# Will this change to a Trainium2 kernel pass its check?

The kernel runs 3 model parts in a row (pe, gru, lumina) on the 8 cores of one Trainium2 chip. It is written with Tile and Bass and kept as a source tree under src/, which a build step joins into one file. The check builds it, runs it in the instruction-level simulator with the race detector on, and compares the outputs with a reference. The source before the change passes.

## The change

~~~diff
--- a/src/lumina/mod.py
+++ b/src/lumina/mod.py
@@ -7,7 +7,7 @@
 def product(nc, a, t, k, s, stream, tk):
     pe = nc.tensor
     stream.need(pe, tk["cond"])
-    s.ct.up(pe.transpose(a.bank_bf(3, 12), t["lvrow"][:, :], k.ident[0:12, 0:12]))
+    s.ct.up(pe.transpose(a.bank_bf(2, 12), t["lvrow"][:, :], k.ident[0:12, 0:12]))
     s.cs.wait(pe, 1)
     for ch in range(c.K):
         stream.need(pe, tk["w_mod"][ch // 4])
@@ -16,7 +16,7 @@
     s.md.up(last)
 def silu(nc, a, t, s):
     s.ct.wait(nc.scalar, 1)
-    s.cs.up(nc.scalar.activation(t["condb"][:, :], a.bank_bf(3, 12), AF.Silu))
+    s.cs.up(nc.scalar.activation(t["condb"][:, :], a.bank_bf(2, 12), AF.Silu))
 def add_bias(nc, a, t, s, stream, tk):
     s.md.wait(nc.vector, 1)
     for n in range(3):
--- a/src/pe/back.py
+++ b/src/pe/back.py
@@ -3,10 +3,11 @@
 from src.pe import ln_m, load, mlp, proj
 def section(tc, a, t, k, ins, stream, tk):
     nc = tc.nc
-    s = sems(tc, "pb", "bb pp px ct cs md mv pj xa st ag fi fm fo ve rs hr tr h2 xm up ge dn fy y fin")
+    s = sems(tc, "pb", "vt vec bb pp px ct cs md mv pj xa st ag fi fm fo ve rs hr tr h2 xm up ge dn fy y fin")
     done = {}
     a.used.clear()
     with tc.tile_critical(name="pe_back", done=done):
+        ln_m.vectors(nc, a, t, k, s, stream, tk)
         mod.product(nc, a, t, k, s, stream, tk)
         proj.project(nc, a, t, s, "g")
         proj.project(nc, a, t, s, "e")
@@ -22,6 +23,7 @@
         for i in range(mlp.M):
             last = mlp.down_e(nc, a, t, i)
         s.dn.up(last)
+        ln_m.store_vectors(nc, a, t, s)
         mod.silu(nc, a, t, s)
         for own in "ge":
             ln_m.store(nc, a, t, s, nc.scalar, own)
--- a/src/pe/front.py
+++ b/src/pe/front.py
@@ -3,9 +3,9 @@
 from src.lumina import load as l_load
 from src.pe import attention, ln_a, load, proj, qkv
 from src.pe import config as c
-PE = "H12 T0 H2 T1 H2 X T2 H1 B T3 H1 C K0 T4 Q0 T5 k0 V0 T6 q0 V1 T7 K1 T8 Q1 T9 k1 V2 q1 V3 K2 Q2 k2 V4 q2"
-ACT = "T0 W T1 D T2 T3 C K0 T4 Q0 T5 V0 T6 V1 T7 K1 T8 Q1 T9 V2 V3 K2 Q2 V4"
-DVE = "A S0 G0 S1 N0 G1 S2 N1 W G2 X S3 N2 B G3 S4 N3 G4 S5 N4 G5 S6 N5 G6 k0 S7 N6 G7 q0 S8 N7 G8 S9 N8 G9 N9 k1 q1 k2 q2"
+PE = "H12 T0 H2 T1 H1 C T2 H1 T3 B K0 T4 Q0 T5 k0 V0 T6 q0 V1 T7 K1 T8 Q1 T9 k1 V2 q1 V3 K2 Q2 k2 V4 q2"
+ACT = "T0 D T1 W T2 C T3 B K0 T4 Q0 T5 V0 T6 V1 T7 K1 T8 Q1 T9 V2 V3 K2 Q2 V4"
+DVE = "S0 G0 S1 N0 G1 S2 N1 G2 A S3 N2 G3 W S4 N3 G4 S5 N4 G5 S6 N5 G6 S7 N6 G7 S8 N7 G8 k0 S9 N8 G9 q0 N9 k1 q1 k2 q2"
 UNIT = {"K": lambda g: 2 * g, "Q": lambda g: 2 * g + 1}
 def steps(order):
     for step in order.split():
@@ -26,8 +26,6 @@
                 ln_a.transpose(nc, a, t, k, s, i)
             elif op == "H":
                 warm(nc, a, t, i)
-            elif op == "X":
-                ln_a.vectors(nc, a, t, k, s, stream, tk)
             elif op == "B":
                 ln_a.biases(nc, a, t, s, stream, tk)
             elif op == "C":
@@ -45,6 +43,8 @@
                 ln_a.scale_weights(nc, t, s, stream, tk, nc.scalar, range(4))
             elif op == "T":
                 ln_a.evacuate(nc, a, t, s, i)
+            elif op == "B":
+                ln_a.store_biases(nc, a, t, s, stream, tk)
             elif op == "C":
                 qkv.table_copies(nc, a, t, s)
             elif op == "V":
@@ -62,10 +62,6 @@
                 ln_a.scale_weights(nc, t, s, stream, tk, nc.vector, range(4, 8))
             elif op == "A":
                 ln_a.gain(nc, t, s, stream, tk)
-            elif op == "X":
-                ln_a.store_vectors(nc, a, t, s)
-            elif op == "B":
-                ln_a.store_biases(nc, a, t, s)
             else:
                 qkv.combine(nc, a, t, s, UNIT[op.upper()](i))
         attention.programs(nc, a, t, k, s)
--- a/src/pe/ln_a.py
+++ b/src/pe/ln_a.py
@@ -4,39 +4,34 @@
 AF = mybir.ActivationFunctionType
 ALU = mybir.AluOpType
 def gain(nc, t, s, stream, tk):
-    for ticket in tk["gb"]:
-        stream.need(nc.vector, ticket)
-    s.vec.up(nc.vector.tensor_copy(t["vec"][:, 50:58], t["gb_a"][:, 0, :]))
-def vectors(nc, a, t, k, s, stream, tk):
-    for ticket in tk["vec"]:
-        stream.need(nc.tensor, ticket)
-    s.vt.up(nc.tensor.transpose(a.bank_bf(7, 64)[:, 0:50], t["vrow"][:, :], k.ident[0:50, 0:50]))
-def store_vectors(nc, a, t, s):
-    s.vt.wait(nc.vector, 1)
-    s.vec.up(nc.vector.tensor_copy(t["vec"][:, 0:50], a.bank_bf(7, 64)[:, 0:50]))
+    stream.need(nc.vector, tk["gb"][0])
+    s.vec.up(nc.vector.tensor_copy(t["gain"][:, :], t["gb_a"][:, 0, :]))
 def biases(nc, a, t, s, stream, tk):
     pe = nc.tensor
-    for ticket in tk["gb"] + tk["w"] + [tk["bv"]]:
+    for ticket in [tk["gb"][1]] + tk["w"] + [tk["bv"]]:
         stream.need(pe, ticket)
+    s.cs.wait(pe, 2)
     b_a = t["gb_a"][:, 1, :]
     for m in range(2):
         for ch in range(c.K):
-            pe.matmul(a.bank(6, 1, at=m), lhsT=t["wraw"][:, m, ch, :], rhs=b_a[:, ch : ch + 1], start=ch == 0, stop=ch == c.K - 1)
-    row = a.bank(6, 128, rows=slice(0, 1), at=64)
+            pe.matmul(a.bank(7, 1, at=m), lhsT=t["wraw"][:, m, ch, :], rhs=b_a[:, ch : ch + 1], start=ch == 0, stop=ch == c.K - 1)
+    row = a.bank(7, 128, rows=slice(0, 1), at=64)
     for ch in range(c.K):
         pe.matmul(row, lhsT=b_a[:, ch : ch + 1], rhs=t["wraw"][:, 2, ch, :], start=ch == 0, stop=False)
     s.bm.up(pe.matmul(row, lhsT=t["ones"][0:1, 0:1], rhs=t["bvraw"][:, :], start=False, stop=True))
-def store_biases(nc, a, t, s):
-    s.bm.wait(nc.vector, 1)
-    s.vec.wait(nc.vector, 2)
-    s.be.up(nc.vector.tensor_tensor(out=t["beff"][:, 0:2], in0=a.bank(6, 2), in1=t["vec"][:, 0:2], op=ALU.add))
-    s.be.up(nc.vector.tensor_copy(t["bvrow"][:, :], a.bank(6, 128, rows=slice(0, 1), at=64)))
+def store_biases(nc, a, t, s, stream, tk):
+    for ticket in tk["bqk"]:
+        stream.need(nc.scalar, ticket)
+    s.bm.wait(nc.scalar, 1)
+    for m in range(2):
+        s.be.up(nc.scalar.activation(t["beff"][:, m : m + 1], a.bank(7, 1, at=m), AF.Identity, bias=t["bqk"][:, m : m + 1]))
+    s.be.up(nc.scalar.copy(t["bvrow"][:, :], a.bank(7, 128, rows=slice(0, 1), at=64)))
 def scale_weights(nc, t, s, stream, tk, eng, chunks):
     s.vec.wait(eng, 1)
     for ticket in tk["w"]:
         stream.need(eng, ticket)
     for ch in chunks:
-        out, w, g = t["wqkv"][:, :, ch, :], t["wraw"][:, :, ch, :], t["vec"][:, 50 + ch : 51 + ch]
+        out, w, g = t["wqkv"][:, :, ch, :], t["wraw"][:, :, ch, :], t["gain"][:, ch : ch + 1]
         if eng is nc.scalar:
             s.ws.up(eng.activation(out, w, AF.Copy, scale=g))
         else:
@@ -54,12 +49,12 @@
     s.rs.up(norm.rstd(nc, t["mv"][:, i, 1:2], t["rs"][:, i : i + 1], k.mhalf[:, 0:1], c.EPS, s.ve))
 def normalize(nc, t, s, i):
     s.rs.wait(nc.vector, i + 1)
-    s.tr.wait(nc.vector, i - 1)
-    s.hr.up(norm.normalize(nc, t["hrow"][:, i % 2, :], t["x"][:, i, :], t["mv"][:, i, 0:1], t["rs"][:, i : i + 1]))
+    s.tr.wait(nc.vector, i - 2)
+    s.hr.up(norm.normalize(nc, t[f"hrow{i % 3}"][:, :], t["x"][:, i, :], t["mv"][:, i, 0:1], t["rs"][:, i : i + 1]))
 def transpose(nc, a, t, k, s, i):
     s.hr.wait(nc.tensor, i + 1)
     s.ht.wait(nc.tensor, i - 1)
-    ps, h = a.bank_bf(i % 2), t["hrow"][:, i % 2, :]
+    ps, h = a.bank_bf(i % 2), t[f"hrow{i % 3}"]
     for ch in range(c.K):
         last = nc.tensor.transpose(ps[:, 128 * ch : 128 * ch + 128], h[:, ch :: c.K], k.ident)
     s.tr.up(last)
--- a/src/pe/ln_m.py
+++ b/src/pe/ln_m.py
@@ -5,6 +5,13 @@
 AF = mybir.ActivationFunctionType
 ALU = mybir.AluOpType
 SLOT = {"g": 10, "e": 11}
+def vectors(nc, a, t, k, s, stream, tk):
+    for ticket in tk["vec"]:
+        stream.need(nc.tensor, ticket)
+    s.vt.up(nc.tensor.transpose(a.bank_bf(3, 48, at=64), t["vrow"][:, :], k.ident[0:48, 0:48]))
+def store_vectors(nc, a, t, s):
+    s.vt.wait(nc.scalar, 1)
+    s.vec.up(nc.scalar.copy(t["vec"][:, :], a.bank_bf(3, 48, at=64)))
 def mv(t, own):
     return t["mv"][0 : OWN[own], SLOT[own], :]
 def rs(t, own):
@@ -54,13 +61,14 @@
             if j % 2:
                 s.tr.up(last)
 def scale(nc, t, s, eng, ch, out, ps):
-    g, b = t["vec"][:, 2 + ch : 3 + ch], t["vec"][:, 10 + ch : 11 + ch]
+    g, b = t["vec"][:, ch : ch + 1], t["vec"][:, 8 + ch : 9 + ch]
     if eng is nc.scalar:
         s.h2.up(eng.activation(out, ps, AF.Identity, bias=b, scale=g))
     else:
         s.h2.up(eng.tensor_scalar(out, ps, g, b, ALU.mult, ALU.add))
 def store(nc, a, t, s, eng, own):
     on_act = eng is nc.scalar
+    s.vec.wait(eng, 1)
     if own == "g":
         s.tr.wait(eng, 2 if on_act else 1)
         for ch in range(5, 8) if on_act else range(5):
--- a/src/pe/load.py
+++ b/src/pe/load.py
@@ -1,7 +1,7 @@
 from concourse import bass
 from src.common import rope
 from src.pe import config as c
-VECS = (("pe_b_q", 0, 1), ("pe_b_k", 1, 1), ("pe_g_m", 2, 8), ("pe_b_m", 10, 8), ("pe_b_up", 18, 32))
+VECS = (("pe_g_m", 0, 8), ("pe_b_m", 8, 8), ("pe_b_up", 16, 32))
 BC = ("pe_ls_a", "pe_b_o", "pe_ls_m", "pe_b_down")
 def first(nc, t, ins, stream):
     k = {}
@@ -9,12 +9,12 @@
     x = ins["pe_x"].rearrange("(n p) d -> p n d", p=128)
     for i in range(c.TILES):
         k["x", i] = stream.load(sp, t["x"][:, i, :], x[:, i, :])
-        if i == 1:
+        if i == 3:
             k["w"] = [stream.load(sp, t["wraw"][:, m, :, :], ins[name].rearrange("(p j) n -> p j n", j=8)) for m, name in enumerate(("pe_w_q", "pe_w_k", "pe_w_v"))]
+    k["cs"] = [x for j, name in enumerate(("pe_cos", "pe_sin")) for x in rope.load(stream, act, ins[name], t["csrow"], j, ((0, 4), (512, 4), (1024, 2)))]
     k["gb"] = [stream.load(act, t["gb_a"][:, j, :], ins[name].rearrange("(p j) -> p j", j=8)) for j, name in enumerate(("pe_g_a", "pe_b_a"))]
-    k["cs"] = [x for j, name in enumerate(("pe_cos", "pe_sin")) for x in rope.load(stream, act, ins[name], t["csrow"], j, ((0, 4), (512, 4), (1024, 2)))]
+    k["bqk"] = [stream.load(act, t["bqk"][:, j : j + 1], ins[name].rearrange("(p o) -> p o", o=1)) for j, name in enumerate(("pe_b_q", "pe_b_k"))]
     k["bv"] = stream.load(act, t["bvraw"][:, :], ins["pe_b_v"][:].partition_broadcast(1))
-    k["vec"] = [stream.load(act, t["vrow"][row : row + n, :], ins[name].rearrange("(c p) -> c p", p=128)) for name, row, n in VECS]
     return k
 def own_rows(nc, t, ins, pid):
     g = ins["pe_x"][c.FIRST :, :].rearrange("(t s) d -> t s d", t=c.STEPS)
@@ -24,8 +24,9 @@
         nc.sync.dma_start(out=t["xo_e"][64 * n : 64 * n + 64, :], in_=ins["pe_x"][bass.ds(pid * 64, 64), 512 * n : 512 * n + 512])
 def second(nc, t, ins, stream, tk):
     k = {}
-    for ticket in tk["w"] + tk["cs"] + tk["vec"]:
+    for ticket in tk["w"] + tk["cs"] + tk["gb"] + tk["bqk"] + [tk["bv"]]:
         stream.need(nc.sync, ticket)
+    k["vec"] = [stream.load(nc.sync, t["vrow"][row : row + n, :], ins[name].rearrange("(c p) -> c p", p=128)) for name, row, n in VECS]
     k["bc"] = [stream.load(nc.sync, t["bc_g"][:, j, :], ins[name][:].partition_broadcast(128)) for j, name in enumerate(BC)]
     k["bc_e"] = []
     for n in range(2):
--- a/src/pe/mlp.py
+++ b/src/pe/mlp.py
@@ -22,7 +22,7 @@
     s.up.up(last)
 def gelu(nc, a, t, s, m):
     s.up.wait(nc.scalar, m + 1)
-    s.ge.up(nc.scalar.activation(t["hid"][:, m, :], a.bank(UP_BANKS[m % 4], 160), AF.Gelu_apprx_tanh, bias=t["vec"][:, 18 + m : 19 + m]))
+    s.ge.up(nc.scalar.activation(t["hid"][:, m, :], a.bank(UP_BANKS[m % 4], 160), AF.Gelu_apprx_tanh, bias=t["vec"][:, 16 + m : 17 + m]))
 def down_g(nc, a, t, s, stream, tk, n):
     for i, m in enumerate(ORDER):
         s.ge.wait(nc.tensor, m + 1)
--- a/src/pe/plan.py
+++ b/src/pe/plan.py
@@ -4,14 +4,18 @@
     "hT": ("A", 20480, (128, 8, 1280), BF),
     "wraw": ("A", 40960, (128, 3, 8, 128), BF),
     "wqkv": ("A", 47104, (128, 3, 8, 128), BF),
-    "hrow": ("A", 53248, (128, 2, 1024), BF),
+    "hrow0": ("A", 53248, (128, 1024), BF),
+    "hrow1": ("A", 55296, (128, 1024), BF),
+    "hrow2": ("D", 30720, (128, 1024), BF),
     "qk0": ("A", 57344, (128, 2, 1280), BF),
     "csrow": ("A", 62464, (128, 2, 10, 32), BF),
     "w_down": ("A", 0, (128, 32, 1024), BF),
     "w_up": ("B", 0, (128, 8, 4096), BF),
     "w_o": ("C", 0, (128, 8, 1024), BF),
     "csdup": ("D", 19456, (128, 2, 10, 128), BF),
-    "vec": ("D", 3136, (128, 66), F32),
+    "vec": ("D", 3136, (128, 48), F32),
+    "gain": ("D", 3328, (128, 8), F32),
+    "bqk": ("D", 3872, (128, 2), BF),
     "gb_a": ("D", 3424, (128, 2, 8), BF),
     "mv": ("D", 3456, (128, 16, 2), F32),
     "rs": ("D", 3584, (128, 16), F32),
@@ -43,7 +47,7 @@
     "xb_e": ("D", 59392, (128, 512), F32),
     "h2T": ("D", 61440, (128, 8, 160), BF),
     "ones": ("D", 64000, (128, 128), BF),
-    "vrow": ("D", 64256, (50, 128), BF),
+    "vrow": ("D", 64256, (48, 128), BF),
     "hid": ("D", 4096, (128, 32, 160), BF),
     "bb_g": ("D", 19456, (96, 1024), F32),
     "bb_e": ("D", 23552, (128, 512), F32),
--- a/src/pe/qkv.py
+++ b/src/pe/qkv.py
@@ -14,7 +14,6 @@
 BLOCKS = ((0, 4, 2, 6, 0), (512, 4, 3, 7, 0), (1024, 2, 4, 5, 0))
 def table_transposes(nc, a, t, k, s):
     s.cd.wait(nc.tensor, 4)
-    s.be.wait(nc.tensor, 2)
     for j in range(2):
         tile = 0
         for at, w, *banks in BLOCKS:
@@ -62,7 +61,7 @@
 def values(nc, a, t, s, v):
     s.ws.wait(nc.tensor, 8)
     s.ht.wait(nc.tensor, 2 * v + 2)
-    s.cs.wait(nc.tensor, 2)
+    s.be.wait(nc.tensor, 3)
     s.vv.wait(nc.tensor, v - 1)
     for i in range(2):
         ps = a.bank(6 + v % 2, 128, at=128 * i)
~~~

## Review

The change moves the vector transpose from the front section to the back section, renumbers banks and waits, and splits hrow into three tiles. src/pe/plan.py holds the placements that the change edits. This look is to find out which tiles lie in region D near the new hrow2, gain and bqk offsets.

~~~text
$ cat -n src/pe/plan.py | sed -n '1,54p'
1	from src.common.arena import BF, F32
2	PLAN = {
3	    "x": ("A", 0, (128, 10, 1024), BF),
4	    "hT": ("A", 20480, (128, 8, 1280), BF),
5	    "wraw": ("A", 40960, (128, 3, 8, 128), BF),
6	    "wqkv": ("A", 47104, (128, 3, 8, 128), BF),
7	    "hrow": ("A", 53248, (128, 2, 1024), BF),
8	    "qk0": ("A", 57344, (128, 2, 1280), BF),
9	    "csrow": ("A", 62464, (128, 2, 10, 32), BF),
10	    "w_down": ("A", 0, (128, 32, 1024), BF),
11	    "w_up": ("B", 0, (128, 8, 4096), BF),
12	    "w_o": ("C", 0, (128, 8, 1024), BF),
13	    "csdup": ("D", 19456, (128, 2, 10, 128), BF),
14	    "vec": ("D", 3136, (128, 66), F32),
15	    "gb_a": ("D", 3424, (128, 2, 8), BF),
16	    "mv": ("D", 3456, (128, 16, 2), F32),
17	    "rs": ("D", 3584, (128, 16), F32),
18	    "beff": ("D", 3648, (128, 4), F32),
19	    "raw": ("D", 3680, (128, 2, 12), F32),
20	    "mx": ("D", 3776, (128, 2, 2, 3), F32),
21	    "tiny": ("D", 3840, (128, 4), F32),
22	    "cosT": ("D", 4096, (128, 1280), BF),
23	    "sinT": ("D", 6656, (128, 1280), BF),
24	    "QT": ("D", 9216, (128, 1280), BF),
25	    "KT": ("D", 11776, (128, 1280), BF),
26	    "V": ("D", 14336, (128, 10, 192), BF),
27	    "bvrow": ("D", 18176, (1, 128), BF),
28	    "bvraw": ("D", 18432, (1, 128), BF),
29	    "rope_tmp": ("D", 32768, (128, 2, 512), BF),
30	    "PT": ("D", 19456, (128, 3, 1024), BF),
31	    "nmx": ("D", 25600, (128, 10, 128), BF),
32	    "nmT": ("D", 28160, (128, 1280), BF),
33	    "rc": ("D", 30720, (128, 2, 256), F32),
34	    "send_g": ("D", 34816, (128, 8, 96), BF),
35	    "send_e": ("D", 36352, (128, 8, 64), BF),
36	    "recv_g": ("D", 37376, (128, 8, 96), BF),
37	    "recv_e": ("D", 38912, (128, 8, 64), BF),
38	    "xo_g": ("D", 39936, (96, 1024), BF),
39	    "xo_e": ("D", 41984, (128, 512), BF),
40	    "bc_g": ("D", 43008, (128, 4, 1024), BF),
41	    "bc_e": ("D", 51200, (128, 4, 512), BF),
42	    "xb_g": ("D", 55296, (96, 1024), F32),
43	    "xb_e": ("D", 59392, (128, 512), F32),
44	    "h2T": ("D", 61440, (128, 8, 160), BF),
45	    "ones": ("D", 64000, (128, 128), BF),
46	    "vrow": ("D", 64256, (50, 128), BF),
47	    "hid": ("D", 4096, (128, 32, 160), BF),
48	    "bb_g": ("D", 19456, (96, 1024), F32),
49	    "bb_e": ("D", 23552, (128, 512), F32),
50	    "h2_g": ("D", 25600, (96, 1024), BF),
51	    "h2_e": ("D", 27648, (128, 512), BF),
52	    "y_g": ("D", 28672, (96, 1024), BF),
53	    "y_e": ("D", 30720, (128, 512), BF),
54	}
~~~

The change rewrites the three engine orders of src/pe/front.py. This look is to find out how the steps are issued on each engine and which semaphores the section holds.

~~~text
$ cat -n src/pe/front.py | sed -n '1,80p'
1	from src.common.sems import sems
2	from src.common.warm import warm
3	from src.lumina import load as l_load
4	from src.pe import attention, ln_a, load, proj, qkv
5	from src.pe import config as c
6	PE = "H12 T0 H2 T1 H2 X T2 H1 B T3 H1 C K0 T4 Q0 T5 k0 V0 T6 q0 V1 T7 K1 T8 Q1 T9 k1 V2 q1 V3 K2 Q2 k2 V4 q2"
7	ACT = "T0 W T1 D T2 T3 C K0 T4 Q0 T5 V0 T6 V1 T7 K1 T8 Q1 T9 V2 V3 K2 Q2 V4"
8	DVE = "A S0 G0 S1 N0 G1 S2 N1 W G2 X S3 N2 B G3 S4 N3 G4 S5 N4 G5 S6 N5 G6 k0 S7 N6 G7 q0 S8 N7 G8 S9 N8 G9 N9 k1 q1 k2 q2"
9	UNIT = {"K": lambda g: 2 * g, "Q": lambda g: 2 * g + 1}
10	def steps(order):
11	    for step in order.split():
12	        yield step[0], int(step[1:] or 0)
13	def section(tc, a, t, k, ins, stream):
14	    nc = tc.nc
15	    s = sems(tc, "pf", "vt vec bm be ws st ag ve rs hr tr ht cd ct cs pj qb rt t1 ro pv vv s mx nm nt st2 ex po ln rc nd pp wo fin")
16	    done = {}
17	    a.used.clear()
18	    with tc.tile_critical(name="pe_front", done=done):
19	        tk = load.first(nc, t, ins, stream)
20	        nc.scalar.preload_act_table_set("natural_log_exp_and_others")
21	        tk |= load.second(nc, t, ins, stream, tk)
22	        for i in range(c.TILES):
23	            ln_a.rstd(nc, t, k, s, i)
24	        for op, i in steps(PE):
25	            if op == "T":
26	                ln_a.transpose(nc, a, t, k, s, i)
27	            elif op == "H":
28	                warm(nc, a, t, i)
29	            elif op == "X":
30	                ln_a.vectors(nc, a, t, k, s, stream, tk)
31	            elif op == "B":
32	                ln_a.biases(nc, a, t, s, stream, tk)
33	            elif op == "C":
34	                qkv.table_transposes(nc, a, t, k, s)
35	            elif op == "V":
36	                qkv.values(nc, a, t, s, i)
37	            elif op in "KQ":
38	                qkv.project(nc, a, t, s, UNIT[op](i))
39	            else:
40	                qkv.rotate(nc, a, t, k, s, UNIT[op.upper()](i))
41	        for op, i in steps(ACT):
42	            if op == "D":
43	                qkv.duplicate(nc, t, s, stream, tk)
44	            elif op == "W":
45	                ln_a.scale_weights(nc, t, s, stream, tk, nc.scalar, range(4))
46	            elif op == "T":
47	                ln_a.evacuate(nc, a, t, s, i)
48	            elif op == "C":
49	                qkv.table_copies(nc, a, t, s)
50	            elif op == "V":
51	                qkv.store_values(nc, a, t, s, i)
52	            else:
53	                qkv.add_bias(nc, a, t, s, UNIT[op](i))
54	        for op, i in steps(DVE):
55	            if op == "S":
56	                ln_a.stats(nc, t, s, stream, tk, i)
57	            elif op == "G":
58	                ln_a.aggregate(nc, t, s, i)
59	            elif op == "N":
60	                ln_a.normalize(nc, t, s, i)
61	            elif op == "W":
62	                ln_a.scale_weights(nc, t, s, stream, tk, nc.vector, range(4, 8))
63	            elif op == "A":
64	                ln_a.gain(nc, t, s, stream, tk)
65	            elif op == "X":
66	                ln_a.store_vectors(nc, a, t, s)
67	            elif op == "B":
68	                ln_a.store_biases(nc, a, t, s)
69	            else:
70	                qkv.combine(nc, a, t, s, UNIT[op.upper()](i))
71	        attention.programs(nc, a, t, k, s)
72	        s.vv.wait(nc.sync, 5)
73	        s.ro.wait(nc.sync, 6)
74	        tk["w_down"] = load.down(nc, t, ins, stream, 1)
75	        tk |= l_load.modulation(nc, t, ins, stream)
76	        proj.fold_scale(nc, t, s, stream, tk)
77	        for eng in (nc.vector, nc.scalar, nc.tensor, nc.gpsimd):
78	            s.fin.up(eng.drain(fusable=True))
79	        done[(s.fin.sem, 4)] = a.touched()
80	    return tk
~~~

src/common/arena.py is likely the place where banks and regions are made. This look is to find out how offsets, banks and the used set are handled.

~~~text
$ cat -n src/common/arena.py | sed -n '1,49p'
1	from concourse import mybir
2	BF = mybir.dt.bfloat16
3	F32 = mybir.dt.float32
4	SIZE = {BF: 2, F32: 4}
5	REGIONS = {"A": (0, 65536), "B": (65536, 65536), "C": (131072, 16384), "D": (147456, 65344)}
6	TOTAL = 212800
7	BANK = 512
8	class Tensors(dict):
9	    def __init__(self, used):
10	        super().__init__()
11	        self.used = used
12	    def __getitem__(self, name):
13	        self.used.add(name)
14	        return super().__getitem__(name)
15	class Arena:
16	    def __init__(self, nc):
17	        self.nc = nc
18	        base = -(-nc.sbuf_base // 32) * 32
19	        self.slab = nc.alloc_sbuf_tensor("arena_slab", [128, TOTAL], mybir.dt.uint8)
20	        self.base = base
21	        self.pairs = [nc.alloc_psum_tensor(f"banks{2 * i}{2 * i + 1}", [128, 2 * BANK], F32) for i in range(4)]
22	        self.used = set()
23	        self.t = Tensors(self.used)
24	    def place(self, plan):
25	        for name, (region, offset, shape, dtype) in plan.items():
26	            start, room = REGIONS[region]
27	            size = SIZE[dtype]
28	            for n in shape[1:]:
29	                size *= n
30	            assert offset % 32 == 0 and offset + size <= room, (name, offset, size, room)
31	            assert name not in self.t, name
32	            self.t[name] = self.nc.alloc_sbuf_tensor_at(name, list(shape), dtype, offset=self.base + start + offset)
33	        return self.t
34	    def bank(self, i, cols=BANK, rows=slice(0, 128), at=0):
35	        start = BANK * (i % 2) + at
36	        assert start + cols <= 2 * BANK
37	        self.used.add(i // 2)
38	        return self.pairs[i // 2][rows, start : start + cols]
39	    def bank_bf(self, i, cols=2 * BANK, rows=slice(0, 128), at=0):
40	        return self.bank(i, cols // 2, rows, at // 2).bitcast(BF)
41	    def whole(self, *names):
42	        out = []
43	        for n in names:
44	            x = self.pairs[n] if isinstance(n, int) else dict.__getitem__(self.t, n)
45	            out.append(x[tuple(slice(None) for _ in x.shape)])
46	        return out
47	    def touched(self, *but):
48	        names = [n for n in self.used if n not in but]
49	        return self.whole(*sorted(names, key=str))
~~~

src/pe/plan.py shows rc at D 30720 and rope_tmp at D 32768, with tiny at 3840, so hrow2 shares bytes with rc. This look is to find out how the norm steps order their reads of hrow.

~~~text
$ cat -n src/pe/ln_a.py | sed -n '1,69p'
1	from concourse import mybir
2	from src.common import norm
3	from src.pe import config as c
4	AF = mybir.ActivationFunctionType
5	ALU = mybir.AluOpType
6	def gain(nc, t, s, stream, tk):
7	    for ticket in tk["gb"]:
8	        stream.need(nc.vector, ticket)
9	    s.vec.up(nc.vector.tensor_copy(t["vec"][:, 50:58], t["gb_a"][:, 0, :]))
10	def vectors(nc, a, t, k, s, stream, tk):
11	    for ticket in tk["vec"]:
12	        stream.need(nc.tensor, ticket)
13	    s.vt.up(nc.tensor.transpose(a.bank_bf(7, 64)[:, 0:50], t["vrow"][:, :], k.ident[0:50, 0:50]))
14	def store_vectors(nc, a, t, s):
15	    s.vt.wait(nc.vector, 1)
16	    s.vec.up(nc.vector.tensor_copy(t["vec"][:, 0:50], a.bank_bf(7, 64)[:, 0:50]))
17	def biases(nc, a, t, s, stream, tk):
18	    pe = nc.tensor
19	    for ticket in tk["gb"] + tk["w"] + [tk["bv"]]:
20	        stream.need(pe, ticket)
21	    b_a = t["gb_a"][:, 1, :]
22	    for m in range(2):
23	        for ch in range(c.K):
24	            pe.matmul(a.bank(6, 1, at=m), lhsT=t["wraw"][:, m, ch, :], rhs=b_a[:, ch : ch + 1], start=ch == 0, stop=ch == c.K - 1)
25	    row = a.bank(6, 128, rows=slice(0, 1), at=64)
26	    for ch in range(c.K):
27	        pe.matmul(row, lhsT=b_a[:, ch : ch + 1], rhs=t["wraw"][:, 2, ch, :], start=ch == 0, stop=False)
28	    s.bm.up(pe.matmul(row, lhsT=t["ones"][0:1, 0:1], rhs=t["bvraw"][:, :], start=False, stop=True))
29	def store_biases(nc, a, t, s):
30	    s.bm.wait(nc.vector, 1)
31	    s.vec.wait(nc.vector, 2)
32	    s.be.up(nc.vector.tensor_tensor(out=t["beff"][:, 0:2], in0=a.bank(6, 2), in1=t["vec"][:, 0:2], op=ALU.add))
33	    s.be.up(nc.vector.tensor_copy(t["bvrow"][:, :], a.bank(6, 128, rows=slice(0, 1), at=64)))
34	def scale_weights(nc, t, s, stream, tk, eng, chunks):
35	    s.vec.wait(eng, 1)
36	    for ticket in tk["w"]:
37	        stream.need(eng, ticket)
38	    for ch in chunks:
39	        out, w, g = t["wqkv"][:, :, ch, :], t["wraw"][:, :, ch, :], t["vec"][:, 50 + ch : 51 + ch]
40	        if eng is nc.scalar:
41	            s.ws.up(eng.activation(out, w, AF.Copy, scale=g))
42	        else:
43	            s.ws.up(eng.tensor_scalar(out, w, g, None, ALU.mult))
44	def stats(nc, t, s, stream, tk, i):
45	    stream.need(nc.vector, tk["x", i])
46	    raw = t["raw"][:, i % 2, :]
47	    for j in range(2):
48	        s.st.up(nc.vector.bn_stats(out=raw[:, 6 * j : 6 * j + 6], in_=t["x"][:, i, 512 * j : 512 * j + 512]))
49	def aggregate(nc, t, s, i):
50	    s.st.wait(nc.vector, 2 * i + 2)
51	    s.ag.up(nc.vector.bn_aggr(out=t["mv"][:, i, :], in_=t["raw"][:, i % 2, :]))
52	def rstd(nc, t, k, s, i):
53	    s.ag.wait(nc.gpsimd, i + 1)
54	    s.rs.up(norm.rstd(nc, t["mv"][:, i, 1:2], t["rs"][:, i : i + 1], k.mhalf[:, 0:1], c.EPS, s.ve))
55	def normalize(nc, t, s, i):
56	    s.rs.wait(nc.vector, i + 1)
57	    s.tr.wait(nc.vector, i - 1)
58	    s.hr.up(norm.normalize(nc, t["hrow"][:, i % 2, :], t["x"][:, i, :], t["mv"][:, i, 0:1], t["rs"][:, i : i + 1]))
59	def transpose(nc, a, t, k, s, i):
60	    s.hr.wait(nc.tensor, i + 1)
61	    s.ht.wait(nc.tensor, i - 1)
62	    ps, h = a.bank_bf(i % 2), t["hrow"][:, i % 2, :]
63	    for ch in range(c.K):
64	        last = nc.tensor.transpose(ps[:, 128 * ch : 128 * ch + 128], h[:, ch :: c.K], k.ident)
65	    s.tr.up(last)
66	def evacuate(nc, a, t, s, i):
67	    s.tr.wait(nc.scalar, i + 1)
68	    ps = a.bank_bf(i % 2).rearrange("p (c r) -> p c r", c=c.K)
69	    s.ht.up(nc.scalar.copy(t["hT"][:, :, 128 * i : 128 * i + 128], ps))
~~~

src/pe/front.py gives steps C, K, Q, V to src/pe/qkv.py. This look is to find out which banks and counts those steps use, now that biases move to bank 7 and the wait on be is moved.

~~~text
$ cat -n src/pe/qkv.py | sed -n '1,76p'
1	from concourse import mybir
2	from src.common import rope
3	from src.pe import config as c
4	AF = mybir.ActivationFunctionType
5	ALU = mybir.AluOpType
6	def unit(m):
7	    at, n = c.GROUPS[m // 2]
8	    return (0 if m % 2 else 1), at, n, ("QT" if m % 2 else "KT")
9	def duplicate(nc, t, s, stream, tk):
10	    for ticket in tk["cs"]:
11	        stream.need(nc.scalar, ticket)
12	    for made in rope.duplicate(nc, t["csrow"], t["csdup"], c.TILES):
13	        s.cd.up(made)
14	BLOCKS = ((0, 4, 2, 6, 0), (512, 4, 3, 7, 0), (1024, 2, 4, 5, 0))
15	def table_transposes(nc, a, t, k, s):
16	    s.cd.wait(nc.tensor, 4)
17	    s.be.wait(nc.tensor, 2)
18	    for j in range(2):
19	        tile = 0
20	        for at, w, *banks in BLOCKS:
21	            for n in range(w):
22	                last = rope.transpose(nc, t["csdup"], j, tile, w, n, k.ident, a.bank(banks[j], 128 * w))
23	                tile += 1
24	        s.ct.up(last)
25	def table_copies(nc, a, t, s):
26	    for j, out in enumerate(("cosT", "sinT")):
27	        s.ct.wait(nc.scalar, j + 1)
28	        nc.scalar.copy(t[out][:, 0:1024], a.bank(BLOCKS[0][2 + j], 1024))
29	        s.cs.up(nc.scalar.copy(t[out][:, 1024:1280], a.bank(BLOCKS[2][2 + j], 256)))
30	def project(nc, a, t, s, m):
31	    col, at, n, _ = unit(m)
32	    s.ws.wait(nc.tensor, 8)
33	    s.ht.wait(nc.tensor, (at + n) // 128)
34	    s.cs.wait(nc.tensor, 2)
35	    s.qb.wait(nc.tensor, m - 1)
36	    ps = a.bank(2 + m % 2, n)
37	    for ch in range(c.K):
38	        last = nc.tensor.matmul(ps, lhsT=t["wqkv"][:, col, ch, :], rhs=t["hT"][:, ch, at : at + n], start=ch == 0, stop=ch == c.K - 1)
39	    s.pj.up(last)
40	def add_bias(nc, a, t, s, m):
41	    col, at, n, _ = unit(m)
42	    s.be.wait(nc.scalar, 2)
43	    s.pj.wait(nc.scalar, m + 1)
44	    s.qb.up(nc.scalar.activation(t["qk0"][:, col, at : at + n], a.bank(2 + m % 2, n), AF.Identity, bias=t["beff"][:, col : col + 1]))
45	def rotate(nc, a, t, k, s, m):
46	    col, at, n, _ = unit(m)
47	    s.qb.wait(nc.tensor, m + 1)
48	    s.cs.wait(nc.tensor, 2)
49	    s.t1.wait(nc.tensor, m - 1)
50	    s.rt.up(nc.tensor.matmul(a.bank(4 + m % 2, n), lhsT=k.rot, rhs=t["qk0"][:, col, at : at + n], start=True, stop=True))
51	def combine(nc, a, t, s, m):
52	    col, at, n, out = unit(m)
53	    cols = slice(at, at + n)
54	    tmp, dst = t["rope_tmp"][:, m % 2, 0:n], t[out][:, cols]
55	    s.cs.wait(nc.vector, 2)
56	    s.qb.wait(nc.vector, m + 1)
57	    nc.vector.tensor_tensor(out=dst, in0=t["qk0"][:, col, cols], in1=t["cosT"][:, cols], op=ALU.mult)
58	    s.rt.wait(nc.vector, m + 1)
59	    s.t1.up(nc.vector.tensor_tensor(out=tmp, in0=a.bank(4 + m % 2, n), in1=t["sinT"][:, cols], op=ALU.mult))
60	    s.t1.wait(nc.vector, m + 1)
61	    s.ro.up(nc.vector.tensor_tensor(out=dst, in0=dst, in1=tmp, op=ALU.add))
62	def values(nc, a, t, s, v):
63	    s.ws.wait(nc.tensor, 8)
64	    s.ht.wait(nc.tensor, 2 * v + 2)
65	    s.cs.wait(nc.tensor, 2)
66	    s.vv.wait(nc.tensor, v - 1)
67	    for i in range(2):
68	        ps = a.bank(6 + v % 2, 128, at=128 * i)
69	        for ch in range(c.K):
70	            nc.tensor.matmul(ps, lhsT=t["hT"][:, ch, 128 * (2 * v + i) : 128 * (2 * v + i) + 128], rhs=t["wqkv"][:, 2, ch, :], start=ch == 0, stop=False)
71	        last = nc.tensor.matmul(ps, lhsT=t["ones"][0:1, :], rhs=t["bvrow"][:, :], start=False, stop=True)
72	    s.pv.up(last)
73	def store_values(nc, a, t, s, v):
74	    s.pv.wait(nc.scalar, v + 1)
75	    out = t["V"][:, 2 * v : 2 * v + 2, :].rearrange("p n (x d) -> p n x d", x=3)[:, :, 0::2, :]
76	    s.vv.up(nc.scalar.copy(out, a.bank(6 + v % 2, 256).rearrange("p (n x d) -> p n x d", n=2, x=2)))
~~~

Front order places H1 after C in the change, so this look is to find out which bank warm writes and which tile it reads.

~~~text
$ cat -n src/common/warm.py | sed -n '1,5p'
1	def warm(nc, a, t, n, bank=7, times=4):
2	    ones = t["ones"][:, :].unsqueeze(1).broadcast_to([128, times, 128])
3	    for _ in range(n):
4	        last = nc.tensor.matmul(a.bank(bank, 128 * times).rearrange("p (n c) -> p n c", n=times), lhsT=t["ones"][:, :], rhs=ones, start=True, stop=True)
5	    return last
~~~

hrow2 shares D 30720 with rc, so the first write of rc must come after the last transpose of hrow2. This look is to find out behind which waits the attention steps of src/pe/attention.py run.

~~~text
$ cat -n src/pe/attention.py | sed -n '1,75p'
1	from concourse import mybir
2	from src.common import attend
3	from src.pe import config as c
4	AF = mybir.ActivationFunctionType
5	BLOCKS = (512, 768, 1024, 0, 256)
6	Q, PER = 256, 5
7	CHUNKS = ((0, 512), (512, 512), (1024, 256))
8	SPREAD = (1, 1, 1, 1, 2)
9	def head(h):
10	    return slice(64 * h, 64 * h + 64)
11	def tile(b, i):
12	    return BLOCKS[b] // 128 + i
13	def use(p):
14	    return 2 * p + p // 6
15	def score_pair(nc, a, t, s, p):
16	    b, i, (at, w) = p // 6, p % 6 // 3, CHUNKS[p % 3]
17	    u = use(p)
18	    s.mx.wait(nc.tensor, u - 1)
19	    if p == 0:
20	        s.ro.wait(nc.tensor, 6)
21	        s.ht.wait(nc.tensor, 10)
22	        s.qb.wait(nc.tensor, 6)
23	    q = slice(128 * tile(b, i), 128 * tile(b, i) + 128)
24	    for h in range(2):
25	        last = nc.tensor.matmul(a.bank((u + h) % 3, w), lhsT=t["QT"][head(h), q], rhs=t["KT"][head(h), at : at + w], start=True, stop=True)
26	    s.s.up(last)
27	def max_pair(nc, a, t, s, p):
28	    s.s.wait(nc.vector, p + 1)
29	    i = p // 3
30	    for h in range(2):
31	        s.mx.up(attend.maxima(nc, a.bank((use(p) + h) % 3, CHUNKS[p % 3][1]), t["mx"][:, i % 2, h, p % 3 : p % 3 + 1]))
32	def negate(nc, t, s, i):
33	    s.mx.wait(nc.vector, use(3 * i + 2) + 2)
34	    out = t["nmx"][:, tile(i // 2, i % 2), :].rearrange("p (x d) -> p x d", x=2)[:, :, 0]
35	    s.nm.up(attend.negate(nc, t["mx"][:, i % 2, :, :], out))
36	def turn_maxima(nc, a, t, k, s, b):
37	    u = use(6 * b + 5) + 2
38	    s.mx.wait(nc.tensor, u - 2)
39	    s.nm.wait(nc.tensor, 2 * b + 2)
40	    ps = a.bank_bf(u % 3, 256, rows=slice(0, 65))
41	    for i in range(2):
42	        last = nc.tensor.transpose(ps[:, 128 * i : 128 * i + 128], t["nmx"][:, tile(b, i), 0:65], k.ident)
43	    s.nt.up(last)
44	def store_maxima(nc, a, t, s, b):
45	    u = use(6 * b + 5) + 2
46	    s.nt.wait(nc.vector, b + 1)
47	    s.mx.up(nc.vector.tensor_copy(t["nmT"][0:65, BLOCKS[b] : BLOCKS[b] + Q], a.bank_bf(u % 3, 256, rows=slice(0, 65))))
48	def scores(nc, a, t, s, n):
49	    b, pair = n // PER, 4 + 2 * (n % 2)
50	    s.mx.wait(nc.tensor, use(6 * b + 5) + 3)
51	    s.ex.wait(nc.tensor, n - 1)
52	    if n == 0:
53	        s.t1.wait(nc.tensor, 6)
54	        s.vv.wait(nc.tensor, 5)
55	    q = slice(BLOCKS[b], BLOCKS[b] + Q)
56	    for kt in range(2):
57	        j = 2 * (n % PER) + kt
58	        keys = slice(128 * j, 128 * j + 128)
59	        for h in range(2):
60	            nc.tensor.matmul(a.bank(pair + h, Q, at=Q * kt), lhsT=t["KT"][head(h), keys], rhs=t["QT"][head(h), q], start=kt == 0, stop=False, skip_group_check=True)
61	    for h in range(2):
62	        r = slice(64 * h, 64 * h + 1)
63	        both = t["nmT"][r, q].unsqueeze(1).broadcast_to([1, 2, Q])
64	        last = nc.tensor.matmul(a.bank(pair + h).rearrange("p (n q) -> p n q", n=2), lhsT=t["ones"][r, :], rhs=both, start=False, stop=True, skip_group_check=True)
65	    s.st2.up(last)
66	def exponentials(nc, a, t, s, n):
67	    s.st2.wait(nc.scalar, n + 1)
68	    s.po.wait(nc.scalar, n - 2)
69	    s.ex.up(nc.scalar.activation(t["PT"][:, n % 3, :], a.bank(4 + 2 * (n % 2), 1024), AF.Exp, scale=c.SCALE))
70	def weigh(nc, a, t, s, n):
71	    b = n // PER
72	    s.ex.wait(nc.tensor, n + 1)
73	    if n % PER == 0:
74	        s.nd.wait(nc.tensor, 2 * b)
75	    for kt in range(2):
~~~

This look is to find out the rest of the attention programs in src/pe/attention.py, with the writes of rc if they stand there.

~~~text
$ cat -n src/pe/attention.py | sed -n '76,133p'
76	        j = 2 * (n % PER) + kt
77	        for h in range(2):
78	            last = nc.tensor.matmul(a.bank(3, Q, at=Q * h), lhsT=t["V"][:, j, 64 * h : 64 * h + 128], rhs=t["PT"][:, n % 3, 512 * h + Q * kt : 512 * h + Q * kt + Q],
79	                                    start=j == 0 and h == 0, stop=j == c.TILES - 1, skip_group_check=True)
80	    s.po.up(last)
81	def invert(nc, a, t, s, b):
82	    s.po.wait(nc.scalar, PER * b + PER)
83	    s.nd.wait(nc.scalar, 2 * b - 2)
84	    rc = t["rc"][:, b % 2, :]
85	    for h in range(2):
86	        s.ln.up(attend.log_sums(nc, a.bank(3, Q, rows=head(1 - h), at=Q * h), rc[head(h)]))
87	    s.ln.wait(nc.scalar, 2 * b + 2)
88	    s.rc.up(attend.inverse(nc, rc))
89	def divide(nc, a, t, s, b):
90	    s.rc.wait(nc.vector, b + 1)
91	    at = BLOCKS[b]
92	    for h in range(2):
93	        ps, rc = a.bank(3, Q, rows=head(h), at=Q * h), t["rc"][head(h), b % 2, :]
94	        if at < c.FIRST:
95	            out = t["send_e"][head(h), at // 64 : at // 64 + 4, :]
96	            cut = lambda x: x.rearrange("p (r i) -> p r i", r=4)
97	        else:
98	            step = (at - c.FIRST) // 128
99	            out = t["send_g"][head(h), :, :].rearrange("p r (t i) -> p t r i", t=6)[:, step : step + 2, :, :]
100	            cut = lambda x: x.rearrange("p (t r i) -> p t r i", t=2, r=8)
101	        s.nd.up(attend.weigh(nc, out, cut(ps), cut(rc)))
102	def programs(nc, a, t, k, s):
103	    n_blocks = len(BLOCKS)
104	    for p in range(6):
105	        score_pair(nc, a, t, s, p)
106	    turn_maxima(nc, a, t, k, s, 0)
107	    scores(nc, a, t, s, 0)
108	    for n in range(PER * n_blocks):
109	        b, p = n // PER, 6 * (n // PER + 1) + sum(SPREAD[: n % PER])
110	        if n + 1 < PER * n_blocks and (n + 1) % PER:
111	            scores(nc, a, t, s, n + 1)
112	        if b + 1 < n_blocks:
113	            for x in range(SPREAD[n % PER]):
114	                score_pair(nc, a, t, s, p + x)
115	        weigh(nc, a, t, s, n)
116	        if n % PER == PER - 1 and b + 1 < n_blocks:
117	            turn_maxima(nc, a, t, k, s, b + 1)
118	            scores(nc, a, t, s, n + 1)
119	    for n in range(PER * n_blocks):
120	        exponentials(nc, a, t, s, n)
121	        if n % PER == PER - 1:
122	            invert(nc, a, t, s, n // PER)
123	    for b in range(n_blocks):
124	        for p in range(6 * b, 6 * b + 6):
125	            max_pair(nc, a, t, s, p)
126	            if p % 6 == 3:
127	                negate(nc, t, s, 2 * b)
128	            if p % 6 == 0 and b > 1:
129	                divide(nc, a, t, s, b - 2)
130	        negate(nc, t, s, 2 * b + 1)
131	        store_maxima(nc, a, t, s, b)
132	    divide(nc, a, t, s, n_blocks - 2)
133	    divide(nc, a, t, s, n_blocks - 1)
~~~

src/common/warm.py writes 512 columns of bank 7, and the changed PE order runs H1 after C, whose second table lies in banks 6 and 7 until table_copies. The bank 7 overlap matters as a race or as wrong values. This look is to find out what the pages say of the race detector.

~~~text
$ grep -rnE '[Rr]ace.?detect|data race|semaphore race' docs
(library or docs, not printed)
~~~

The grep in docs pointed to lines 189 and 206 of docs/trainium-docs/memories/02-psum.md, where the detector joins two engines by bank and quadrant. This look is to find out how such an unordered pair is named and treated.

~~~text
$ cat -n docs/trainium-docs/memories/02-psum.md | sed -n '183,212p'
(library or docs, not printed)
~~~

In the bank 7 overlap, H1 stands on nc.tensor after T2 and table_copies on nc.scalar after T2. The question for the check is whether the detector reports that pair.

## Verdict

1. The change moves C ahead of T2 in PE, leaves H1 after T2, and moves biases to bank 7. warm.py lines 1-4 write 512 columns of bank 7. BLOCKS (qkv.py 14) puts the second table in banks 6, 7 and 5; table_copies (line 28) reads 6 and 7 on nc.scalar.
2. Before: PE ended its H steps before C (front.py 6), and project waited on cs 2.
3. Now: PE runs C, T2, H1, T3, B. ACT runs T2, then C. T2 waits on hr 3 and ht 1, neither from table_copies; H1 has no wait; the new cs wait stands in B, after H1. ACT's copy waits on ct 2, and T2 before it on tr 3, both before H1. Nothing orders H1's write with that read: this fires.
4. hrow2 against rc (D 30720): invert waits on po, behind scores and ht 10, which follows each T; closed.
5. Counts: be 3 guards bvrow and bank 7 in values; N waits tr i-2 for three hrow tiles; closed.
6. Step 3 weighs most: data race.

Forecast: data race.

## The check

~~~text
tile_stack_pe_gru_lumina.py: 40 modules, 1514 lines
E   concourse.bass_interp.WorkerRaceCondition: Worker process crashed during simulation: 1 (exit code 1), 2 (exit code 1), 3 (exit code 1), 4 (exit code 1), 5 (exit code 1), 6 (exit code 1), 7 (exit code 1), 8 (exit code 1)
E   Worker 1 raised bass_rust.PsumBankConflict: PSUM bank conflict (core 0): Activation READ(banks67) and the earlier PE WRITE(banks67) both use PSUM bank 7, partitions 0-31, and nothing orders them: the earlier instruction is PE instruction #60 and engine Activation is only synchronized with PE instructions through #59. Two engines may not access one 2048-byte PSUM bank within the same 32-partition quadrant at the same time, reads included and whether or not their bytes overlap (here partitions 0-127 on PE and 0-127 on Activation): the bank is one single-ported RAM per partition and the hardware does not arbitrate. On trn2 the NEFF runs to completion and NRT reports TRAINIUM_NC_ERROR_TYPE_PSUM_COLLISION (NRT_EXEC_COMPLETED_WITH_ERR, code 1004), a colliding read can return corrupted data and a colliding Activation or DVE write is mostly dropped; measured for every pairing of a PE write, an Activation read or write and a DVE read or write in one block, clean across quadrants and across banks. Order the two with a semaphore wait, or put them on different banks. (neuron-cc's scheduler f
E   Prior Instruction I-361 :  PE Matmult out=[dt.float32@banks67_set+512:[[1024, 128], [1, 512]]] in=[dt.bfloat16@timed_kernel/ones_154_set:[[128, 128], [0, 4], [1, 128]], dt.bfloat16@timed_kernel/ones_154_set:[[128, 128], [1, 128]]] start_tensor_calc=True stop_tensor_calc=True tile_size=(128, 128) tile_position=(0, 0)  layer=timed_kernel
E   Current Instruction I-649 : ACT TensorCopy wait:S[pf_ct]>=2 out=[dt.bfloat16@timed_kernel/sinT_132_set:[[1280, 128], [1, 1024]]] in=[dt.float32@banks67_set:[[1024, 128], [1, 1024]]]  layer=timed_kernel
E   Prior WRITE AP: PhysicalAccessPattern(ap=[[1024, 128], [1, 512]], offset=512, dtype=dt.float32, dynamic_ap_info=None, memref='banks67', memsetref='banks67_set', shape_register=None, bass_ap=None)
E   Current READ AP: PhysicalAccessPattern(ap=[[1024, 128], [1, 1024]], offset=0, dtype=dt.float32, dynamic_ap_info=None, memref='banks67', memsetref='banks67_set', shape_register=None, bass_ap=None)
E   Prior Instruction Traceback:
E     File "test_sim_stack_pe_gru_lumina.py", line 1161, in test_tile_stack_pe_gru_lumina
E       _rtest()
E     File "test_sim_stack_pe_gru_lumina.py", line 867, in test_tile_stack_pe_gru_lumina
E       _ret = tile_stack_pe_gru_lumina_kernel(tc, ins, outs)
E     File "src/main.py:8, in tile_stack_pe_gru_lumina_kernel
E       schedule__run(tc, ins, outs)
E     File "src/schedule.py:32, in schedule__run
E       tk = pe_front__section(tc, a, t, k, ins, stream)
E     File "src/pe/front.py:28, in pe_front__section
E       common_warm__warm(nc, a, t, i)
E     File "src/common/warm.py:4, in common_warm__warm
E       last = nc.tensor.matmul(a.bank(bank, 128 * times).rearrange("p (n c) -> p n c", n=times), lhsT=t["ones"][:, :], rhs=ones, start=True, stop=True)
E   Current Instruction Traceback:
E     File "test_sim_stack_pe_gru_lumina.py", line 1161, in test_tile_stack_pe_gru_lumina
E       _rtest()
E     File "test_sim_stack_pe_gru_lumina.py", line 867, in test_tile_stack_pe_gru_lumina
E       _ret = tile_stack_pe_gru_lumina_kernel(tc, ins, outs)
E     File "src/main.py:8, in tile_stack_pe_gru_lumina_kernel
E       schedule__run(tc, ins, outs)
E     File "src/schedule.py:32, in schedule__run
E       tk = pe_front__section(tc, a, t, k, ins, stream)
E     File "src/pe/front.py:49, in pe_front__section
E       pe_qkv__table_copies(nc, a, t, s)
E     File "src/pe/qkv.py:27, in pe_qkv__table_copies
E       nc.scalar.copy(t[out][:, 0:1024], a.bank(pe_qkv__BLOCKS[0][2 + j], 1024))
E   (The other workers' errors are in this exception's `raised`, and on stderr.)
1 failed
~~~

## Finding the cause

The run answered yes: the detector names the warm matmul of PE and the table copy of ACT on bank 7. The remaining question is whether the changed kernel passes once both warm steps stand ahead of C on PE, and whether the BF bias in bqk is accepted.

The message names PsumBankConflict on bank 7: a PE warm matmul (warm.py line 4, from front.py line 28) and the ACT copy of sinT (qkv.py line 28 before the change, 27 after it). The changed PE line in front.py puts H1 after C and T2. C writes the second table into banks 6, 7 and 5; H1 then overwrites all 512 columns of bank 7. The copy on ACT waits on ct 2, reached at the end of C, and follows T2, which waits on tr 3, reached at the end of T2. H1 comes after both and has no wait, so nothing orders its write with the copy; the next wait of PE on cs stands later, in B. Before the change each H step stood ahead of C.

~~~diff
--- a/src/pe/front.py
+++ b/src/pe/front.py
@@ -3,7 +3,7 @@
 from src.lumina import load as l_load
 from src.pe import attention, ln_a, load, proj, qkv
 from src.pe import config as c
-PE = "H12 T0 H2 T1 H1 C T2 H1 T3 B K0 T4 Q0 T5 k0 V0 T6 q0 V1 T7 K1 T8 Q1 T9 k1 V2 q1 V3 K2 Q2 k2 V4 q2"
+PE = "H12 T0 H2 T1 H1 T2 H1 C T3 B K0 T4 Q0 T5 k0 V0 T6 q0 V1 T7 K1 T8 Q1 T9 k1 V2 q1 V3 K2 Q2 k2 V4 q2"
 ACT = "T0 D T1 W T2 C T3 B K0 T4 Q0 T5 V0 T6 V1 T7 K1 T8 Q1 T9 V2 V3 K2 Q2 V4"
 DVE = "S0 G0 S1 N0 G1 S2 N1 G2 A S3 N2 G3 W S4 N3 G4 S5 N4 G5 S6 N5 G6 S7 N6 G7 S8 N7 G8 k0 S9 N8 G9 q0 N9 k1 q1 k2 q2"
 UNIT = {"K": lambda g: 2 * g, "Q": lambda g: 2 * g + 1}
~~~

The kernel will likely pass. H1 then comes before C on PE, so ct 2 covers its write to bank 7, and ACT keeps T2, C, T3 in the matching order, with B after T3. The remaining doubt is the BF bias of bqk.

~~~text
tile_stack_pe_gru_lumina.py: 40 modules, 1514 lines
Relative error of output 0 in the simulator: 3.135e-03
Relative error of output 1 in the simulator: 4.352e-03
Relative error of output 2 in the simulator: 4.836e-03
1 passed
~~~

## Why

In the changed src/pe/front.py, the PE order ran C, T2, H1. Step C (table_transposes in src/pe/qkv.py) put part of the second table into bank 7, and H1 (src/common/warm.py) then wrote 512 columns of that same bank. On ACT, table_copies copied banks 6 and 7 into sinT after waiting for ct 2, a count reached at the end of C, before H1. ACT's preceding T2 waited for tr 3, also reached before H1. The first run reported PsumBankConflict, with the warm matmul as PE instruction #60 and ACT synchronized only through #59. Moving C behind that H1, with nothing else altered, gave a passing run.

In the source before the change and in the version that passed, every H step preceded C on PE; the order with H1 after C failed.

Read before the verdict: src/pe/plan.py:1-54, src/pe/front.py:1-80, src/common/arena.py:1-49, src/pe/ln_a.py:1-69, src/pe/qkv.py:1-76, src/common/warm.py:1-5, src/pe/attention.py:1-75, src/pe/attention.py:76-133, docs/trainium-docs/memories/02-psum.md:183-212.
